# Will this change to a Trainium2 kernel pass its check?

The kernel runs 3 model parts in a row (electra, cnx2, lstm) on the 8 cores of one Trainium2 chip. It is written with Tile and Bass and kept as a source tree under src/, which a build step joins into one file. The check builds it, runs it in the instruction-level simulator with the race detector on, and compares the outputs with a reference. The source before the change passes.

## The change

~~~diff
--- a/src/common/stream.py
+++ b/src/common/stream.py
@@ -34,9 +34,9 @@
             while at < len(loads) and (k == len(groups) - 1 or sum(size(out) for _, out, _ in loads[first : at + 1]) <= total):
                 at += 1
             self.groups[key] = (loads[first:at], limit)
-    def advance(self, key):
+    def advance(self, key, after=None):
         self.vectors(self.vectors_later.pop(key, ()))
         loads, limit = self.groups.pop(key, ((), 0))
         if loads:
-            self.load(loads, self.env.tile(key)[:], limit)
+            self.load(loads, self.env.tile(key)[:] if after is None else after, limit)
 
--- a/src/loads.py
+++ b/src/loads.py
@@ -8,7 +8,14 @@
     env.stream.vectors(small + c_load.vector_loads(env))
     env.stream.vectors_later = {"e_got_a": ll["small"]}
     env.stream.load(now)
-    rest = c_load.loads(env, 0) + c_load.loads(env, 1) + ll["in"] + ll["back"] + ll["out"] + ll["up"] + ll["down"]
+    rest = c_load.loads(env, 0) + c_load.loads(env, 1) + ll["in"] + ll["back"]
     sizes = {"e_got_a": 3.1, "c_edges": 0.9, "c_hall_0_2": 0.6, "c_sizes_0": 0.7, "c_got_0_2": 1.4, "c_hall_1_2": 0.9, "c_sizes_1": 0.75}
-    env.stream.plan({key: (mb * 1e6, LIMIT) for key, mb in sizes.items()} | {"l_xin_2": (0, 300_000)}, rest)
+    env.stream.plan({key: (mb * 1e6, LIMIT) for key, mb in sizes.items()} | {"l_xin_2": (0, LIMIT)}, rest)
+    tail = ll["out"] + ll["up"] + ll["down"]
+    counts = {"state 0": 5, "state 1": 4, "state 2": 2, "state 3": 2, "state 4": 2, "state 5": 2, "state 6": 2, "state 7": 2, "state 8": 1}
+    at = 0
+    for key, n in counts.items():
+        env.stream.groups[key] = (tail[at : at + n], LIMIT)
+        at += n
+    assert at == len(tail), (at, len(tail))
 
--- a/src/lstm/chain.py
+++ b/src/lstm/chain.py
@@ -21,6 +21,7 @@
     ps = recur.drive(env, 0)
     for i in range(STEPS):
         recur.step(env, i, ps)
+        env.stream.advance(f"state {i}", env.tile("l_trail")[:, i])
         side.go("unpack", 1)
         if i + 1 < STEPS:
             ps = recur.drive(env, i + 1)
~~~

## Review

The change takes the loads of out, up and down out of the planned list and puts them in nine groups, issued after recurrence steps 0 to 8. This read of the stream file is to find out how a load is issued, on which queue, and what its limit and its after operand do.

~~~text
$ cat -n src/common/stream.py | sed -n '1,60p'
1	RING = 12
2	LIMIT = 4_000_000
3	def size(ap):
4	    n = 2
5	    for d in ap.shape:
6	        n *= d
7	    return n
8	class Stream:
9	    def __init__(self, env):
10	        self.env, self.groups, self.vectors_later = env, {}, {}
11	        self.rings = [[env.tc.alloc_semaphore(f"stream_{k}_{n}") for n in range(RING)] for k in range(2)]
12	        self.turn = 0
13	    def load(self, loads, after=None, limit=LIMIT):
14	        nc, ring = self.env.nc, self.rings[self.turn % 2]
15	        self.turn += 1
16	        if after is not None:
17	            nc.sync.keepalive_nop([nc.sync.lower_ap(after)])
18	        sizes = [size(out) for _, out, _ in loads]
19	        done, over = {}, 0
20	        with self.env.tc.tile_critical(name=f"stream_{self.turn}", done=done):
21	            for n, (name, out, in_) in enumerate(loads):
22	                while over < n and (sum(sizes[over : n + 1]) > limit or n - over >= RING):
23	                    nc.sync.wait_ge(ring[over % RING], 16 * (over // RING + 1))
24	                    over += 1
25	                nc.sync.dma_start(out=out, in_=in_).then_inc(ring[n % RING], 16)
26	                done.setdefault((ring[n % RING], 16 * (n // RING + 1)), []).append(self.env.tile(name)[:])
27	    def vectors(self, loads):
28	        for _, out, in_ in loads:
29	            self.env.nc.gpsimd.dma_start(out=out, in_=in_)
30	    def plan(self, groups, loads):
31	        at = 0
32	        for k, (key, (total, limit)) in enumerate(groups.items()):
33	            first = at
34	            while at < len(loads) and (k == len(groups) - 1 or sum(size(out) for _, out, _ in loads[first : at + 1]) <= total):
35	                at += 1
36	            self.groups[key] = (loads[first:at], limit)
37	    def advance(self, key):
38	        self.vectors(self.vectors_later.pop(key, ()))
39	        loads, limit = self.groups.pop(key, ((), 0))
40	        if loads:
41	            self.load(loads, self.env.tile(key)[:], limit)
~~~

The change rewrites the load plan in this file. This read is to find out where the lists named in, back, out, up and down come from, before the planned groups are compared with the counts.

~~~text
$ cat -n src/loads.py | sed -n '1,40p'
1	from src.cnx2 import load as c_load
2	from src.common.stream import LIMIT
3	from src.electra import load as e_load
4	from src.lstm import load as l_load
5	def plan_loads(env):
6	    ll = l_load.loads(env)
7	    small, now = e_load.loads(env)
8	    env.stream.vectors(small + c_load.vector_loads(env))
9	    env.stream.vectors_later = {"e_got_a": ll["small"]}
10	    env.stream.load(now)
11	    rest = c_load.loads(env, 0) + c_load.loads(env, 1) + ll["in"] + ll["back"] + ll["out"] + ll["up"] + ll["down"]
12	    sizes = {"e_got_a": 3.1, "c_edges": 0.9, "c_hall_0_2": 0.6, "c_sizes_0": 0.7, "c_got_0_2": 1.4, "c_hall_1_2": 0.9, "c_sizes_1": 0.75}
13	    env.stream.plan({key: (mb * 1e6, LIMIT) for key, mb in sizes.items()} | {"l_xin_2": (0, 300_000)}, rest)
~~~

The change puts an advance after each recurrence step in the chain. This read is to find out what stands around the new point.

~~~text
$ cat -n src/lstm/chain.py | sed -n '1,60p'
1	from src.cnx2 import emit
2	from src.common.env import ACT
3	from src.common.warm import warm
4	from src.electra import emit as e_emit
5	from src.electra.config import SECOND
6	from src.lstm import project, recur, tail
7	from src.lstm.config import CHUNKS, STEPS
8	EMITS = ("cnx2 emit", "electra emit a", "electra emit b")
9	def run(env):
10	    side, projection = env.side, project.Projection(env)
11	    side.finish("electra b")
12	    env.nc.scalar.preload_act_table(ACT.Sigmoid)
13	    side.finish("lstm prepare")
14	    side.add("cnx2 emit", emit.emit(env))
15	    side.add("electra emit b", e_emit.emit(env, SECOND))
16	    side.add("unpack", emit.unpack(env))
17	    warm(env, 4)
18	    side.go("unpack")
19	    env.stream.advance("l_xin_2")
20	    names = [f"tail {c}" for c in range(len(CHUNKS))]
21	    ps = recur.drive(env, 0)
22	    for i in range(STEPS):
23	        recur.step(env, i, ps)
24	        side.go("unpack", 1)
25	        if i + 1 < STEPS:
26	            ps = recur.drive(env, i + 1)
27	        if i > 0:
28	            projection.step(i - 1)
29	            for c, (first, steps) in enumerate(CHUNKS):
30	                if first + steps == i:
31	                    side.add(names[c], tail.tail(env, c, projection.ps))
32	        side.share(EMITS, 3 if i < 4 else 1)
33	        warm(env, 1 if any(n in side.stages for n in names) else 6)
34	        for name in names:
35	            side.window(name, 2)
36	    warm(env, 6)
37	    projection.step(STEPS - 1)
38	    side.finish(*EMITS)
39	    side.add(names[-1], tail.tail(env, len(CHUNKS) - 1, projection.ps))
40	    side.race(names[-1])
~~~

The loads file showed that ll supplies out, up and down from the lstm load module. This read asks how many loads out, up and down hold.

~~~text
$ cat -n src/lstm/load.py | sed -n '1,45p'
1	import concourse.bass as bass
2	from src.common import vectors
3	from src.common.env import ALU
4	from src.lstm.config import BANKS, D, GATES, GROUPS, KT, OWN, SEQ, SLIM, WIDE, XK
5	from src.lstm.plan import HID
6	def mine(env, weight, gate=0):
7	    return weight[:, bass.ds(env.ranks["sync"] * OWN + gate * D, OWN)]
8	def by_unit(name, tile, weight):
9	    rows = weight.rearrange("(r k u) c -> r u k c", r=8, k=KT)
10	    return [(name, tile[SLIM * r : SLIM * (r + 1)], rows[r]) for r in range(8)]
11	def loads(env):
12	    i = {n.removeprefix("lstm_"): v for n, v in env.ins.items() if n.startswith("lstm_")}
13	    t, at = env.tile, bass.ds(env.ranks["gpsimd"] * OWN, OWN)
14	    w_in = []
15	    for g in range(GATES):
16	        for name, lo in (("l_in", 0), ("l_in2", 768)):
17	            w_in.append((name, t(name)[:, :, g, :], mine(env, i["w_in"][lo : lo + 768, :], g).rearrange("(k p) c -> p k c", p=128)))
18	    small = [("l_bin", t("l_bin")[:], i["b_in"][:].rearrange("(g c) -> g c", c=D).unsqueeze(0)[:, :, at])]
19	    for name, source in (("l_h", "h0"), ("l_c0", "c0")):
20	        for j in range(GROUPS):
21	            small.append((name, t(name)[j * SEQ : (j + 1) * SEQ, :WIDE], i[source][:, j * WIDE : (j + 1) * WIDE]))
22	    small += vectors.loads(env, "l_hid", HID)
23	    small += [(a, t(a)[:], i[b][:].unsqueeze(0)) for a, b in (("l_bo", "b_o"), ("l_bdown", "b_mdown"))]
24	    small += [(a, t(a)[:], i[b][:].unsqueeze(0).broadcast_to([128, OWN])) for a, b in (("l_g", "g_m"), ("l_b", "b_m"))]
25	    back = [load for g in range(GATES) for load in by_unit("l_back", t("l_back")[:, :, g, :], mine(env, i["w_back"][:, :], g))]
26	    out = by_unit("l_wo", t("l_wo")[:], i["w_o"][:, :])
27	    up = by_unit("l_up", t("l_up")[:], i["w_mup"][:, :])
28	    wide = i["w_mdown"][:, :].rearrange("(k p) c -> p k c", p=128)
29	    down = [("l_down", t("l_down")[:, k : k + 4], wide[:, k : k + 4]) for k in range(0, 24, 4)]
30	    return {"in": w_in, "small": small, "back": back, "out": out, "up": up, "down": down}
31	def clear_pads(env):
32	    env.nc.gpsimd.memset(env.tile("l_h")[:, WIDE:], 0.0)
33	def prepare(env):
34	    nc = env.nc
35	    vectors.turn(env, "l_hid", BANKS["prepare"])
36	    nc.vector.tensor_copy(env.tile("l_gc")[:, 1], env.tile("l_c0")[:])
37	    yield
38	    for k in range(XK):
39	        nc.vector.tensor_tensor(env.tile("l_in")[:, k], env.tile("l_in")[:, k], env.tile("l_in2")[:, k], ALU.add)
40	        yield
~~~

The lists give 8 for out, 8 for up and 6 for down, 22 in sum, as the new counts give; up part 7 falls to state 5 and the last down part to state 8. The chain file showed projection.step(i - 1) behind the new advance. This read asks which kt slices of l_wo step 0 needs.

~~~text
$ cat -n src/lstm/project.py | sed -n '1,40p'
1	from src.lstm.config import BANKS, CHUNKS, KT, OWN, SEQ, slot
2	def bias_row(env, ps, n, bias):
3	    env.nc.tensor.matmul(ps, lhsT=env.tile("ones")[0:1, :n], rhs=bias, start=True, stop=False)
4	class Projection:
5	    def __init__(self, env):
6	        self.env, self.ps = env, None
7	    def step(self, i):
8	        env, nc = self.env, self.env.nc
9	        first, steps = next(c for c in CHUNKS if c[0] <= i < sum(c))
10	        if i == first:
11	            self.ps = env.arena.turn(BANKS["proj"], [steps * SEQ, OWN], name="proj")
12	        out = self.ps[(i - first) * SEQ : (i - first + 1) * SEQ, :]
13	        bias_row(env, out, SEQ, env.tile("l_bo")[:])
14	        for kt in range(KT):
15	            q, b = slot(kt)
16	            nc.tensor.matmul(out, lhsT=env.tile("l_trail")[:, i + 1, q, b, :], rhs=env.tile("l_wo")[:, kt, :], start=False, stop=kt == KT - 1)
~~~

Projection step 0 reads every kt slice of l_wo, and it stands behind the state 1 advance that ends its loads. This read asks when the tail reads l_up and l_down.

~~~text
$ cat -n src/lstm/tail.py | sed -n '1,50p'
1	from src.common.env import ALU
2	from src.common.weave import AWAY
3	from src.lstm import mlp
4	from src.lstm.config import CHUNKS, HT, OWN, SEQ
5	from src.lstm.norm import normalize, share_statistics, tiles
6	def tail(env, i, ps):
7	    nc, t, (first, steps) = env.nc, tiles(env, i), CHUNKS[i]
8	    rows = slice(first * SEQ, (first + steps) * SEQ)
9	    nc.vector.tensor_tensor(t("z")[:], ps[:], t("res")[:], ALU.add)
10	    share_statistics(env, i)
11	    yield AWAY
12	    normalize(env, i)
13	    yield AWAY
14	    for m in range(HT):
15	        mlp.up(env, i, m)
16	        mlp.share(env, i, m)
17	        yield
18	    for ys in mlp.down(env, i):
19	        if ys is None:
20	            yield
21	    nc.vector.tensor_tensor(t("y")[:], ys[:], t("z")[:], ALU.add)
22	    every = env.dram["y2"]
23	    env.exchange.collect(every[rows, :], lambda r: every[rows, r * OWN : (r + 1) * OWN], t("y")[:], env.outs[2][rows, :])
~~~

This read asks which function of src/lstm/mlp.py reads l_up and l_down, and how many yields stand ahead.

~~~text
$ cat -n src/lstm/mlp.py | sed -n '1,50p'
1	from src.common.env import ACT
2	from src.common.vectors import column
3	from src.lstm.config import BANKS, CHUNKS, HT, KT, OWN, SEQ
4	from src.lstm.norm import tiles
5	from src.lstm.plan import HID
6	from src.lstm.project import bias_row
7	def up(env, i, m):
8	    nc, t, n = env.nc, tiles(env, i), CHUNKS[i][1] * SEQ
9	    ps = env.arena.turn(BANKS["up"], [128, n], name="lup")
10	    for kt in range(KT):
11	        nc.tensor.matmul(ps[:], lhsT=env.tile("l_up")[:, kt, m * 128 : (m + 1) * 128], rhs=t("hin")[:, kt, :], start=kt == 0, stop=kt == KT - 1)
12	    nc.scalar.activation(t("hid")[:, m, :], ps[:], ACT.Relu, bias=column(env, "l_hid", HID, "lstm_b_mup")[:, m : m + 1])
13	def share(env, i, m):
14	    t, n = tiles(env, i), CHUNKS[i][1] * SEQ
15	    if n > 32:
16	        env.exchange.gather(t("hall")[:, :, m, :], t("hid")[:, m, :], "R p n -> S p R n")
17	    elif m == HT - 1:
18	        env.exchange.gather(t("hall")[:], t("hid")[:], "R p m n -> S p R m n")
19	def down(env, i):
20	    nc, t, n = env.nc, tiles(env, i), CHUNKS[i][1] * SEQ
21	    ps = env.arena.bank(BANKS["down"][i], [n, OWN], name="ldown")
22	    bias_row(env, ps[:], n, env.tile("l_bdown")[:])
23	    for m in range(HT):
24	        for r in range(8):
25	            nc.tensor.matmul(ps[:], lhsT=t("hall")[:, r, m, :], rhs=env.tile("l_down")[:, HT * r + m, :], start=False, stop=(m, r) == (HT - 1, 7))
26	        if m < HT - 1:
27	            yield None
28	    yield ps
~~~

The tail yields AWAY twice, then one yield per up column block; down's first block reads l_down at HT times r, across the whole tile. This read asks how window and AWAY pace those yields.

~~~text
$ cat -n src/common/weave.py | sed -n '1,55p'
1	DONE, AWAY = object(), object()
2	def run_all(stage):
3	    for _ in stage:
4	        pass
5	class Side:
6	    def __init__(self):
7	        self.stages = {}
8	    def add(self, name, stage):
9	        assert name not in self.stages, name
10	        self.stages[name] = stage
11	    def step(self, name):
12	        got = next(self.stages[name], DONE)
13	        if got is DONE:
14	            del self.stages[name]
15	        return got
16	    def go(self, name, quanta=1):
17	        for _ in range(quanta):
18	            if name not in self.stages:
19	                return
20	            self.step(name)
21	    def window(self, name, quanta):
22	        for _ in range(quanta):
23	            if name not in self.stages or self.step(name) in (AWAY, DONE):
24	                return
25	    def finish(self, *names):
26	        for name in names:
27	            while name in self.stages:
28	                self.step(name)
29	    def share(self, names, quanta):
30	        for name in names:
31	            while quanta and name in self.stages:
32	                self.step(name)
33	                quanta -= 1
34	    def race(self, first):
35	        while self.stages:
36	            for name in reversed([*self.stages]):
37	                self.window(name, 9 if name == first else 1)
~~~

Window steps a stage twice unless it gives AWAY, while the last l_down part is loaded at state 8. This read asks for HT and CHUNKS.

~~~text
$ cat -n src/lstm/config.py | sed -n '1,30p'
1	D, GATES, SEQ, STEPS, OWN = 1536, 4, 32, 12, 192
2	GROUPS, WIDE, SLIM = 4, 48, 16
3	KT = 12
4	XK = 6
5	HIDDEN, MINE = 3072, 384
6	HT = MINE // 128
7	EPS = 1e-5
8	SPLIT = ("core_a", "core_b", "hbm")
9	SHARDS = {
10	    "lstm_h0": (None, SPLIT),
11	    "lstm_c0": (None, SPLIT),
12	    "lstm_w_o": (None, SPLIT),
13	    "lstm_b_o": (SPLIT,),
14	    "lstm_g_m": (SPLIT,),
15	    "lstm_b_m": (SPLIT,),
16	    "lstm_w_mup": (None, SPLIT),
17	    "lstm_b_mup": (SPLIT,),
18	    "lstm_w_mdown": (None, SPLIT),
19	    "lstm_b_mdown": (SPLIT,),
20	}
21	CHUNKS = ((0, 4), (4, 4), (8, 3), (11, 1))
22	BANKS = {"prepare": (5, 6), "gates": (0, 1), "proj": (2, 3), "flip": (4,), "up": (5,), "down": (6, 6, 0, 1)}
23	def slot(kt):
24	    j, t = divmod(kt, 3)
25	    return (2 * j + t, 0) if t < 2 else (2 * j, 1)
~~~

HT is 3, and tail 0, added at step 4, likely reaches down at step 7. A matmul would be traced ahead of the load of part of l_down. This search asks whether any file of lib/concourse reports a read of uninitialised memory, and with what name.

~~~text
$ grep -rnE '[Uu]ninitiali[sz]ed|never.written|unwritten|not yet written|detect_uninit|init_nan|nan_init|poison' lib/concourse
(library or docs, not printed)
~~~

The earlier search pointed to lib/concourse/timeline_sim.py line 176 for a check of uninitialised reads. This search asks whether bass_interp.py carries the same check.

~~~text
$ grep -rnE 'check_uninitialized_reads|[Uu]ninitiali' lib/concourse
(library or docs, not printed)
~~~

The library lines showed that an uninitialised-read check exists, on by default. The traced order puts a matmul on l_down[:, 21] in step 7 and its load in step 8.

## Verdict

1. The change issues out, up and down (8 + 8 + 6 = 22 loads) in nine groups after recurrence steps, instead of from the planned list, whose last group, l_xin_2, is issued at src/lstm/chain.py line 19, ahead of every step. The counts also sum to 22.
2. l_wo: parts 0 to 4 come at state 0, 5 to 7 at state 1. Projection step 0 (chain.py line 28, i = 1) follows state 1. Closed.
3. l_up: its last part comes at state 5. Tail 0 is added at i = 4 (0 + 4); window takes two steps unless AWAY (src/common/weave.py lines 21 to 24). The two AWAY yields use i = 4 and 5; the up blocks m = 0, 1 run at i = 6. Closed.
4. l_down: parts 0 to 4 come by state 7; the last, columns 20 to 23, at state 8. At i = 7 window takes up block m = 2, then down m = 0. With HT = 3, src/lstm/mlp.py line 25 reads columns 0, 3, ... 21. Column 21 is traced at i = 7, its load at i = 8. Before, the load was traced ahead of the matmul. This fires and weighs most.
5. Result: matmul reads unloaded SBUF: bad read.

Forecast: bad read.

## The check

~~~text
tile_stack_electra_cnx2_lstm.py: 47 modules, 1440 lines
E   concourse.bass_interp.WorkerFailure: Worker process crashed during simulation: 1 (exit code 1), 3 (exit code 1), 5 (exit code 1)
E   Worker 1 raised RuntimeError: Attempt to read data for sbuf tensor l_down_189 (id: 37) accessed memory that's uninitialized [len(self.mem_ids) = 223]
E   caused by RuntimeError: in instruction I-3485: OpDebugInfo(OpDebugInfoData { op_name: None, tensorizer_id: None, filename: Some("tile_stack_electra_cnx2_lstm.py"), lineno: Some(1317), bass_funcname: Some("lstm_mlp__down"), kernel_name: Some("test_tile_stack_electra_cnx2_lstm:timed_kernel"), 
E   (The other workers' errors are in this exception's `raised`, and on stderr.)
1 failed
~~~

## Finding the cause

The check did report the read: l_down is named as uninitialised in down, for worker 1. Workers 3 and 5 crashed too. This search asks whether check.log names the same tensor for them, and any other kind of error.

~~~text
$ grep -rnE 'RuntimeError|uninitialized|conflicting|RaceCondition|SemaphoreRace|[Dd]eadlock|in instruction|in_?_?[Rr]ange|mem_ids' check.log
17:RuntimeError: in instruction I-3485: OpDebugInfo(OpDebugInfoData { op_name: None, tensorizer_id: None, filename: Some("tile_stack_electra_cnx2_lstm.py"), lineno: Some(1317), bass_funcname: Some("lstm_mlp__down"), kernel_name: Some("test_tile_stack_electra_cnx2_lstm:timed_kernel"), 
33:RuntimeError: Attempt to read data for sbuf tensor l_down_189 (id: 37) accessed memory that's uninitialized [len(self.mem_ids) = 223]
35:RuntimeError: in instruction I-3485: OpDebugInfo(OpDebugInfoData { op_name: None, tensorizer_id: None, filename: Some("tile_stack_electra_cnx2_lstm.py"), lineno: Some(1317), bass_funcname: Some("lstm_mlp__down"), kernel_name: Some("test_tile_stack_electra_cnx2_lstm:timed_kernel"), 
51:RuntimeError: Attempt to read data for sbuf tensor l_down_189 (id: 37) accessed memory that's uninitialized [len(self.mem_ids) = 223]
53:RuntimeError: in instruction I-3485: OpDebugInfo(OpDebugInfoData { op_name: None, tensorizer_id: None, filename: Some("tile_stack_electra_cnx2_lstm.py"), lineno: Some(1317), bass_funcname: Some("lstm_mlp__down"), kernel_name: Some("test_tile_stack_electra_cnx2_lstm:timed_kernel"), 
69:RuntimeError: Attempt to read data for sbuf tensor l_down_189 (id: 37) accessed memory that's uninitialized [len(self.mem_ids) = 223]
84:E   Worker 1 raised RuntimeError: Attempt to read data for sbuf tensor l_down_189 (id: 37) accessed memory that's uninitialized [len(self.mem_ids) = 223]
85:E   caused by RuntimeError: in instruction I-3485: OpDebugInfo(OpDebugInfoData { op_name: None, tensorizer_id: None, filename: Some("tile_stack_electra_cnx2_lstm.py"), lineno: Some(1317), bass_funcname: Some("lstm_mlp__down"), kernel_name: Some("test_tile_stack_electra_cnx2_lstm:ti
~~~

Four of the printed lines name l_down as uninitialised (33, 51, 69 and 84), the instruction lines name I-3485 in down, and no race or deadlock line is shown. This patch asks whether the check passes once all six l_down parts are issued by state 6, one step ahead of the first down matmuls.

The message names l_down, read uninitialised in down of src/lstm/mlp.py. Its first block, m = 0, reads columns HT * r with HT = 3, up to column 21, at line 25. Tail 0 is added at step 4 of src/lstm/chain.py; window stops at the two AWAY yields in steps 4 and 5, takes up blocks 0 and 1 in step 6, and up block 2 plus down block 0 in step 7. The counts line added to src/loads.py gives state 7 the l_down parts 3 and 4 and leaves the last, columns 20 to 23, to state 8. That load is traced one step after the matmul on column 21, so no load of column 21 is traced ahead of that matmul. Before the change, all loads of the tile were traced ahead of step 0.

~~~diff
--- a/src/loads.py
+++ b/src/loads.py
@@ -12,7 +12,7 @@
     sizes = {"e_got_a": 3.1, "c_edges": 0.9, "c_hall_0_2": 0.6, "c_sizes_0": 0.7, "c_got_0_2": 1.4, "c_hall_1_2": 0.9, "c_sizes_1": 0.75}
     env.stream.plan({key: (mb * 1e6, LIMIT) for key, mb in sizes.items()} | {"l_xin_2": (0, LIMIT)}, rest)
     tail = ll["out"] + ll["up"] + ll["down"]
-    counts = {"state 0": 5, "state 1": 4, "state 2": 2, "state 3": 2, "state 4": 2, "state 5": 2, "state 6": 2, "state 7": 2, "state 8": 1}
+    counts = {"state 0": 5, "state 1": 4, "state 2": 3, "state 3": 3, "state 4": 3, "state 5": 2, "state 6": 2}
     at = 0
     for key, n in counts.items():
         env.stream.groups[key] = (tail[at : at + n], LIMIT)
~~~

The check likely passes: 5 + 4 + 3 + 3 + 3 + 2 + 2 = 22 loads keep the assertion true, l_wo still ends at state 1, l_up ends at state 4, and l_down ends at state 6, ahead of the matmuls of step 7.

~~~text
tile_stack_electra_cnx2_lstm.py: 47 modules, 1440 lines
Relative error of output 0 in the simulator: 2.749e-03
Relative error of output 1 in the simulator: 4.247e-03
Relative error of output 2 in the simulator: 5.148e-03
1 passed
~~~

## Why

The changed src/loads.py left l_down columns 20 to 23 to group "state 8". In src/lstm/chain.py, tail 0 is added at step 4; window stops at an AWAY yield in steps 4 and 5, runs up blocks 0 and 1 in step 6, then up block 2 and down block 0 in step 7. Down block 0 reads column 21 (src/lstm/mlp.py line 25), one step before its load is traced. The failing run named l_down as uninitialized in down, without naming a column. The patch issued all six l_down loads by state 6 and passed; it moved each of them and some l_up loads earlier, so the runs do not isolate the column. In these runs, the kernel failed with an l_down load traced after tail 0's first down matmuls, and passed with all six traced before them.

Read before the verdict: src/common/stream.py:1-60, src/loads.py:1-40, src/lstm/chain.py:1-60, src/lstm/load.py:1-45, src/lstm/project.py:1-40, src/lstm/tail.py:1-50, src/lstm/mlp.py:1-50, src/common/weave.py:1-55, src/lstm/config.py:1-30.
